# Will this change to a Trainium2 kernel pass its check?

The kernel runs 3 model parts in a row (switch, bloom560, glmedge) on the 8 cores of one Trainium2 chip. It is written with Tile and Bass and kept as a source tree under src/, which a build step joins into one file. The check builds it, runs it in the instruction-level simulator with the race detector on, and compares the outputs with a reference. The source before the change passes.

## The change

~~~diff
--- a/src/bloom560/mlp.py
+++ b/src/bloom560/mlp.py
@@ -2,6 +2,7 @@
 from src.bloom560.outproj import HALVES
 from src.common.columns import turned
 from src.common.kernel import ACTF
+from src.common.order import finished
 BANKS = ((None, 2, 7, 3), (4, 5, 6, 3))
 def up(k, side, ready=None):
     nc, a, pe, act, s = k.nc, k.a, k.pe, k.act, k.nc.scalar
@@ -49,11 +50,13 @@
     return done
 def round_partial(k, half, tick):
     k.pe.wait(k.nc.vector, tick)
-    return k.dve(k.nc.vector.tensor_copy((k.a.pp_0, k.a.pp_1)[half][:], k.a.bank((2, 7)[half])))
+    k.dve(k.nc.vector.tensor_copy((k.a.pp_0, k.a.pp_1)[half][:], k.a.bank((2, 7)[half])), by=2)
+    finished(k, k.dve, f"pp_{half}", before=1)
 def round_own(k, half, tick):
     lo, hi = HALVES[half]
     k.pe.wait(k.nc.vector, tick)
-    return k.dve(k.nc.vector.tensor_copy((k.a.y1b_0, k.a.y1b_1)[half][:], k.a.ps[:, lo:hi]))
+    k.dve(k.nc.vector.tensor_copy((k.a.y1b_0, k.a.y1b_1)[half][:], k.a.ps[:, lo:hi]), by=2)
+    finished(k, k.dve, f"y1b_{half}", before=1)
 def add_partial(k, half):
     lo, hi = HALVES[half]
     return k.pe(k.nc.tensor.matmul(k.a.ps[:, lo:hi], k.a.ident[:], (k.a.pr_0, k.a.pr_1)[half][:], start=False, stop=True, skip_group_check=True))
--- a/src/bloom560/sections.py
+++ b/src/bloom560/sections.py
@@ -42,7 +42,9 @@
         load.load_up(k, (3,))
         load.load_row_biases(k)
         load.load_down(k, range(4))
+        glm_load.load_gate(k, range(EARLIER))
         attention.attention(k)
+EARLIER = 3
 def project(k):
     nc = k.nc
     with section(
@@ -53,12 +55,10 @@
     ):
         touch(k, pe="wo2 wu2_0 wu2_1 wu2_2 wu2_3 wd2_0 wd2_1", act="hid2", dve="z3 h3t x3r")
         rest(k, "mix2")
-        glm_load.load_gate_up(k)
+        glm_load.load_gate(k, range(EARLIER, 8))
         outproj.begin(k)
         warm(k, 2, 4)
         ticks = outproj.project(k)
-        k.pe.wait(nc.sync, ticks[-1])
-        glm_load.load_down(k)
         ready = outproj.norm(k, ticks)
         finished(k, k.act, "h3t")
         finished(k, k.dve, "h3t")
@@ -69,13 +69,18 @@
         k.dve.wait(nc.tensor, kept)
         mlp.down(k, 0, 0, range(EARLY), gelu)
 EARLY = 6
+def load_on(k):
+    with section(k, "glm_loads"):
+        rest(k, "h3t")
+        glm_load.load_up(k)
+        glm_load.load_down(k)
 def neighbour(k):
     nc, v = k.nc, k.nc.vector
     with section(
         k, "bloom_neighbour",
-        pe="ps h3p hid2 hr2 wu2_0 wu2_1 wu2_2 wu2_3 wd2_0 wd2_1 wd2_2 wd2_3 part2 sum3",
+        pe="ps h3p hid2 hr2 wu2_0 wu2_1 wu2_2 wu2_3 wd2_0 wd2_1 wd2_2 wd2_3",
         act="colv w3u",
-        dve="ps colv w3g part2 x3r hid2",
+        dve="ps colv w3g",
     ):
         gate, up = glm_mlp.Fold(k, k.a.w3g), glm_mlp.Fold(k, k.a.w3u)
         gate.multiply(on_dve=True)
@@ -88,8 +93,8 @@
         finished(k, k.dve, "pq3")
         up.multiply(range(2))
         glm_front.add_kept(k, sums)
+        finished(k, k.dve, "part2", "x3r", "hid2", "hr2")
         mlp.round_partial(k, 0, mlp.down(k, 1, 0, range(4, FT), stop=True))
-        finished(k, k.dve, "pp_0")
         mlp.down(k, 1, 1, range(8), start=True)
 def rows(k):
     with section(
@@ -103,7 +108,7 @@
         finished(k, k.dve, "z4")
         up.multiply(range(2, 8))
         mlp.round_partial(k, 1, mlp.down(k, 1, 1, range(8, FT), stop=True))
-        finished(k, k.dve, "pp_1", "ps")
+        finished(k, k.dve, "ps")
         up.add(range(2), done=2)
         mlp.down(k, 0, 0, range(EARLY, FT))
 def feed(k):
@@ -114,7 +119,7 @@
     ):
         rest(k, "z4")
         mlp.round_own(k, 0, mlp.add_partial(k, 0))
-        finished(k, k.dve, "y1b_0", "ps")
+        finished(k, k.dve, "ps")
         glm_mlp.Fold(k, k.a.w3u).add(range(2, 8), done=8)
         mlp.down(k, 0, 1, range(10))
 
--- a/src/common/order.py
+++ b/src/common/order.py
@@ -13,8 +13,8 @@
             self.seen[engine] = tick
     def reset(self):
         self.n, self.seen = 0, {}
-def finished(k, counter, *names):
-    k.early.setdefault((counter.sem, counter.n), []).extend(getattr(k.a, x)[:] for x in names)
+def finished(k, counter, *names, before=0):
+    k.early.setdefault((counter.sem, counter.n - before), []).extend(getattr(k.a, x)[:] for x in names)
 @contextmanager
 def section(k, name, **uses):
     counters = dict(pe=k.pe, act=k.act, dve=k.dve, pool=k.pool)
--- a/src/common/warm.py
+++ b/src/common/warm.py
@@ -8,7 +8,7 @@
     for name in pe.split():
         nc.tensor.matmul(k.a.bank(bank)[0:1, 0:1], column(name), k.a.zeros[:, 0:1], start=True, stop=True)
     for names, eng, c, row in ((act, nc.scalar, k.act, 0), (dve, nc.vector, k.dve, 32)):
-        cells = [column(name) for name in names.split()] + [k.a.bank(spare)[row : row + 1, 0:1]]
+        cells = [column(name) for name in names.split()] + ([] if spare is None else [k.a.bank(spare)[row : row + 1, 0:1]])
         for cell in cells:
             rows = slice(0, 128) if cell.shape[0] == 128 else slice(row, row + 1)
             last = eng.activation(cell, k.a.zeros[rows, 0:1], ACTF.Copy) if eng is nc.scalar else eng.memset(cell, 0.0)
--- a/src/glmedge/front.py
+++ b/src/glmedge/front.py
@@ -1,5 +1,7 @@
 from src.common.kernel import ACTF, ALU
 from src.common.norm import mean_square
+from src.common.order import finished
+from src.common.warm import touch
 from src.bloom560.outproj import HALVES
 from src.glmedge.config import EPS, R
 def constants(k):
@@ -29,6 +31,7 @@
     for half, (c, tick) in enumerate(copied):
         c.wait(nc.tensor, tick)
         ticks.append(pe(nc.tensor.matmul(a.bank((6, 3)[half])[0:64, :], a.sum3[:], a.part2[:, 512 * half : 512 * half + 512], start=True, stop=True)))
+    finished(k, pe, "part2", "sum3")
     for half, (eng, c, copy) in enumerate(engines[::-1]):
         pe.wait(eng, ticks[half])
         c(copy(a.pq3[32:64, 512 * half : 512 * half + 512], a.bank((6, 3)[half])[32:64, :]))
@@ -40,6 +43,7 @@
         k.dve(v.tensor_tensor(a.x3r[0:32, lo:hi], a.bank((6, 3)[half])[0:32, :], a.x3r[0:32, lo:hi], op=ALU.add))
 def normalize(k):
     nc, a, v, s, dve, act = k.nc, k.a, k.nc.vector, k.nc.scalar, k.dve, k.act
+    touch(k, act="gate3 r3", dve="y1r z4", spare=None)
     for i, (lo, hi) in enumerate(HALVES):
         dve.wait(s, dve(v.tensor_tensor(a.y1r[0:32, lo:hi], a.x3r[0:32, lo:hi], a.prq3[0:32, lo:hi], op=ALU.add)))
         squared = act(mean_square(nc, s, a.gate3[0:32, 0:512], a.y1r[0:32, lo:hi], R, a.r3[0:32, i : i + 1]))
--- a/src/glmedge/load.py
+++ b/src/glmedge/load.py
@@ -1,10 +1,12 @@
-def load_gate_up(k):
-    st, a = k.stream, k.a
-    for name, tile in (("gate", a.w3g), ("up", a.w3u)):
-        w = k.ins[f"glmedge_w_{name}"][:, :].rearrange("(h p k) f -> h p k f", h=2, p=128)
-        for h in range(2):
-            for k0 in range(0, 8, 2):
-                st.load(tile, tile[:, h, k0 : k0 + 2, :], w[h, :, k0 : k0 + 2, :])
+def load_pieces(k, name, tile, pieces):
+    w = k.ins[f"glmedge_w_{name}"][:, :].rearrange("(h p k) f -> h p k f", h=2, p=128)
+    for i in pieces:
+        h, rows = i // 4, slice(2 * (i % 4), 2 * (i % 4) + 2)
+        k.stream.load(tile, tile[:, h, rows, :], w[h, :, rows, :])
+def load_gate(k, pieces):
+    load_pieces(k, "gate", k.a.w3g, pieces)
+def load_up(k):
+    load_pieces(k, "up", k.a.w3u, range(8))
 def load_down(k):
     w = k.ins["glmedge_w_down"][:, :].rearrange("(p k) f -> p k f", p=128)
     for i in range(6):
--- a/src/glmedge/mlp.py
+++ b/src/glmedge/mlp.py
@@ -59,8 +59,8 @@
             last = nc.tensor.matmul(out, a.hid3[:, m, :], a.wd3[:, m, cols], start=m == 0, stop=m == FT - 1)
         eng, c, copy = (nc.scalar, k.act, nc.scalar.copy) if n % 2 else (nc.vector, k.dve, nc.vector.tensor_copy)
         pe.wait(eng, pe(last))
-        c(copy(getattr(a, f"part3_{n}")[:], out))
-        finished(k, c, f"part3_{n}")
+        c(copy(getattr(a, f"part3_{n}")[:], out), by=2)
+        finished(k, c, f"part3_{n}", before=1)
 def rows(n):
     return slice(32 * (n // 2), 32 * (n // 2) + 16)
 def pieces(k):
@@ -75,6 +75,6 @@
     tick = k.pe(nc.tensor.matmul(total(k, n), a.same16[:], getattr(a, f"parts3_{n}")[:], start=False, stop=True))
     eng, c, copy = (nc.scalar, k.act, nc.scalar.copy) if n % 2 else (nc.vector, k.dve, nc.vector.tensor_copy)
     k.pe.wait(eng, tick)
-    c(copy(getattr(a, f"y2_{n}")[rows(n), :], total(k, n)))
-    finished(k, c, f"y2_{n}")
+    c(copy(getattr(a, f"y2_{n}")[rows(n), :], total(k, n)), by=2)
+    finished(k, c, f"y2_{n}", before=1)
 
--- a/src/glmedge/sections.py
+++ b/src/glmedge/sections.py
@@ -14,7 +14,6 @@
         bloom_mlp.down(k, 0, 1, range(10, FT))
         bloom_mlp.round_own(k, 1, bloom_mlp.add_partial(k, 1))
         finished(k, k.pe, "hid2", "pr_1", "wd2_2", "wd2_3")
-        finished(k, k.dve, "y1b_1")
         mlp.down(k, mlp.gate_up(k, turned))
 def finish(k):
     with section(k, "glm_sum", pe="ps same16 parts3_0 parts3_1 parts3_2 parts3_3 parts3_4 pick3 y1b_0 y1b_1", act="ps", dve="ps"):
--- a/src/schedule.py
+++ b/src/schedule.py
@@ -28,12 +28,13 @@
         outs = [a.h3p[:], a.prq3[0:32, :], a.pr_0[:], a.x4n[:], a.pr_1[:], *(every for _, every, _ in y0.moves() + y1.moves(0))]
         with relay(k, outs) as to:
             to.swap([(a.h3p[:], a.h3t[:])], y0.moves())
+            bloom.load_on(k)
             bloom.neighbour(k)
             to.swap([(a.prq3[0:32, :], a.pq3[32:64, :])])
             to.swap([(a.pr_0[:], a.pp_0[:])])
             bloom.rows(k)
+            to.gather(a.x4n[:], a.z4[1:32:2, :], repeat="R j f -> S (R j) f")
             to.swap([(a.pr_1[:], a.pp_1[:])])
-            to.gather(a.x4n[:], a.z4[1:32:2, :], repeat="R j f -> S (R j) f")
             bloom.feed(k)
             to.move(y1.moves(0))
         on_rank0(k, y0.store)
~~~

## Review

The diff changes finished() in src/common/order.py so that a tile is registered at counter.n minus before. This look follows from that hunk: how does section consume k.early, and what do by=2 and the counters do to the recorded tick?

~~~text
$ cat -n src/common/order.py | sed -n '1,60p'
1	from contextlib import contextmanager
2	class Counter:
3	    def __init__(self, tc, name, engine):
4	        self.sem, self.engine, self.n = tc.alloc_semaphore(name), engine, 0
5	        self.seen = {}
6	    def __call__(self, ins, by=1):
7	        ins.then_inc(self.sem, by)
8	        self.n += by
9	        return self.n
10	    def wait(self, engine, tick):
11	        if tick > self.seen.get(engine, 0):
12	            engine.wait_ge(self.sem, tick)
13	            self.seen[engine] = tick
14	    def reset(self):
15	        self.n, self.seen = 0, {}
16	def finished(k, counter, *names):
17	    k.early.setdefault((counter.sem, counter.n), []).extend(getattr(k.a, x)[:] for x in names)
18	@contextmanager
19	def section(k, name, **uses):
20	    counters = dict(pe=k.pe, act=k.act, dve=k.dve, pool=k.pool)
21	    for c in counters.values():
22	        c.reset()
23	    k.stream.reset()
24	    k.early, done = {}, {}
25	    with k.tc.tile_critical(name=name, done=done):
26	        yield
27	        for which, names in uses.items():
28	            c = counters[which]
29	            assert c.n, (name, which)
30	            done.setdefault((c.sem, c.n), []).extend(getattr(k.a, x)[:] for x in names.split())
31	        for key, tensors in (*k.early.items(), *k.stream.done.items()):
32	            done.setdefault(key, []).extend(tensors)
~~~

The lines showed section in src/common/order.py:24-32 turning k.early into done, keyed by semaphore and tick, merged with k.stream.done, and adding the section-end names at c.n. The diff puts load_on in a section of its own with streams only. Which sections exist around it, and what does the attention section declare as used while load_gate(range(3)) runs there?

~~~text
$ cat -n src/bloom560/sections.py | sed -n '1,80p'
1	from src.bloom560 import attention, front, load, mlp, outproj, prepare
2	from src.bloom560.config import FT
3	from src.common.kernel import ACTF
4	from src.common.norm import LN_EXP
5	from src.common.order import finished, section
6	from src.common.stream import rest
7	from src.common.warm import touch, warm
8	from src.glmedge import front as glm_front
9	from src.glmedge import load as glm_load
10	from src.glmedge import mlp as glm_mlp
11	from src.switch import combine
12	def begin(k):
13	    with section(
14	        k, "bloom_norm",
15	        pe="ps comb back_in ident z2 zeros vrows vquads wraw2 ba2 wext2 bx2",
16	        act="ps zeros y0b mv2 z2t",
17	        dve="ps y0b st2 mv2 z2 cols bias2",
18	    ):
19	        touch(k, pe="comb", act="z2t", dve="y0b z2")
20	        k.act.wait(k.nc.scalar, k.act(k.nc.scalar.activation(k.a.y0b[:, 767:768], k.a.zeros[:, 0:1], ACTF.Copy)))
21	        rest(k, "back")
22	        load.load_up(k, (2,))
23	        warm(k, 4, 4)
24	        ticks = combine.combine(k)
25	        summed = prepare.bias_sums(k)
26	        front.norm(k, *ticks)
27	        finished(k, k.dve, "z2t")
28	        prepare.biases(k, summed)
29	def attend(k):
30	    with section(
31	        k, "bloom_attention",
32	        pe="ps ident wqkv2 zall2_0 zall2_1 zall2_2 zall2_3 vt2 qa2 qb2 k2 p2 pt2 v2 nat2 zeros",
33	        act="ps zeros bias2 qa2 vt2 v2 s2 negm2 p2 pt2 mix2",
34	        dve="ps bias2 qa2 qb2 k2 v2 alibi2 negm2 s2 pt2 rec2 nat2 mix2",
35	        pool="pick3 sum3",
36	    ):
37	        glm_front.constants(k)
38	        touch(k, pe="wqkv2", act="qa2 vt2 v2 p2", dve="k2 qb2 s2 mix2")
39	        prepare.pad(k)
40	        warm(k, 3, 4)
41	        rest(k, "z2t")
42	        load.load_up(k, (3,))
43	        load.load_row_biases(k)
44	        load.load_down(k, range(4))
45	        attention.attention(k)
46	def project(k):
47	    nc = k.nc
48	    with section(
49	        k, "bloom_outproj",
50	        pe="ps zeros ones brow2 ident y0b got2 wo2 z3 hid2 wu2_0 wu2_1 wu2_2 wu2_3 wd2_0 wd2_1",
51	        act="ps zeros mv2 shift2 z3 colv hid2 cols",
52	        dve="ps st2 mv2 shift2 z3 colv x3r",
53	    ):
54	        touch(k, pe="wo2 wu2_0 wu2_1 wu2_2 wu2_3 wd2_0 wd2_1", act="hid2", dve="z3 h3t x3r")
55	        rest(k, "mix2")
56	        glm_load.load_gate_up(k)
57	        outproj.begin(k)
58	        warm(k, 2, 4)
59	        ticks = outproj.project(k)
60	        k.pe.wait(nc.sync, ticks[-1])
61	        glm_load.load_down(k)
62	        ready = outproj.norm(k, ticks)
63	        finished(k, k.act, "h3t")
64	        finished(k, k.dve, "h3t")
65	        for lo, _ in outproj.HALVES:
66	            biased = outproj.row_bias(k, 1, lo)
67	        kept = glm_front.keep_rows(k, k.pe(biased))
68	        gelu = mlp.up(k, 0, ready)
69	        k.dve.wait(nc.tensor, kept)
70	        mlp.down(k, 0, 0, range(EARLY), gelu)
71	EARLY = 6
72	def neighbour(k):
73	    nc, v = k.nc, k.nc.vector
74	    with section(
75	        k, "bloom_neighbour",
76	        pe="ps h3p hid2 hr2 wu2_0 wu2_1 wu2_2 wu2_3 wd2_0 wd2_1 wd2_2 wd2_3 part2 sum3",
77	        act="colv w3u",
78	        dve="ps colv w3g part2 x3r hid2",
79	    ):
80	        gate, up = glm_mlp.Fold(k, k.a.w3g), glm_mlp.Fold(k, k.a.w3u)
~~~

The hunk at src/glmedge/load.py uses k.stream.load, and section uses k.stream.reset and k.stream.done. This follows from those names: where is the stream class, and how does it count, wait and share semaphores?

~~~text
$ grep -rnE 'stream|Stream' src
src/bloom560/sections.py:6:from src.common.stream import rest
src/bloom560/load.py:2:    st, a, ins = k.stream, k.a, k.ins
src/bloom560/load.py:11:        k.stream.load(k.a.wo2, k.a.wo2[:, 4 * h : 4 * h + 4, :], w[:, 4 * h : 4 * h + 4, :])
src/bloom560/load.py:16:        k.stream.load(tile, tile[:], w[c, :, :, :])
src/bloom560/load.py:21:        k.stream.load(tile, tile[:], w[c, :, :, :])
src/bloom560/load.py:24:        k.stream.load(k.a.brow2, k.a.brow2[0:1, i, :], k.ins[f"bloom560_{name}"][:].unsqueeze(0))
src/switch/sections.py:7:from src.common.stream import landed, rest
src/switch/route.py:6:    g, st, a = k.ins["switch_gates"], k.stream, k.a
src/switch/front.py:11:    return dict.fromkeys(range(first, first + n), k.stream.load(k.a.x1all, k.a.x1all[:, first : first + n, :], x[:, i : i + n, :]))
src/switch/load.py:5:    st, a, pb = k.stream, k.a, k.ins["switch_pos_bias"]
src/switch/load.py:13:        k.stream.load(wo1, out, w[head, :, :, :])
src/switch/load.py:15:    k.stream.load(k.a.xo, k.a.xo[:], src(k.ins["switch_x"], k.pid_sp * (32 * D), (256 * D, 4), (D, 32), (1, D)))
src/switch/load.py:20:    return [k.stream.load(tile, tile[:, n * i : n * i + n, :], w[:, n * i : n * i + n, :]) for i in range(3)]
src/switch/qkv.py:12:    return {m: k.stream.load(a.w_raw, a.w_raw[:, m, :, :], ins[f"switch_w_{'qkv'[m]}"][:, :].rearrange("(p k) c -> p k c", p=128)) for m in names}
src/common/stream.py:2:class Stream:
src/common/stream.py:23:    k.stream.done.setdefault(ticket, []).extend(tensor[:] for tensor, _, _ in loads)
src/common/stream.py:29:    k.stream.load(getattr(k.a, name), k.a.first_column(name)[64:65, :], k.ins["bloom560_b_o"][0:1].unsqueeze(0))
src/common/order.py:23:    k.stream.reset()
src/common/order.py:31:        for key, tensors in (*k.early.items(), *k.stream.done.items()):
src/common/columns.py:2:from src.common.stream import bunch
src/common/columns.py:12:    a, st, ins = k.a, k.stream, k.ins
src/common/exchange.py:45:    with k.tc.collective(replica_groups=CORES, shared_outs=outs, sems=len(outs) + gathers, stream="swap") as cc:
src/common/kernel.py:5:from src.common.stream import Stream
src/common/kernel.py:12:        self.stream = Stream(tc)
src/common/kernel.py:17:        return self.stream.load(self.a.index, self.a.index[0:1, 0:1], self.nc.partition_id_tensor[0:1, 0:1].bitcast(I32))
src/glmedge/load.py:2:    st, a = k.stream, k.a
src/glmedge/load.py:11:        k.stream.load(k.a.wd3, k.a.wd3[:, i, :], w[:, i, :])
~~~

The attention section at src/bloom560/sections.py:30-36 declares no w3g, and the old project made sync wait for the last projection tick before the wd3 loads (lines 60-61). The grep placed the stream in src/common/stream.py. How does load number its DMA semaphores, and what does rest(k, "h3t") do at the head of load_on?

~~~text
$ cat -n src/common/stream.py | sed -n '1,40p'
1	RING = 12
2	class Stream:
3	    def __init__(self, tc):
4	        self.queue = tc.nc.sync
5	        self.ring = [tc.alloc_semaphore(f"load{i}") for i in range(RING)]
6	        self.next, self.counts, self.done = 0, [0] * RING, {}
7	    def reset(self):
8	        self.counts, self.done = [0] * RING, {}
9	    def load(self, tensor, out, in_):
10	        i = self.next
11	        self.next = (i + 1) % RING
12	        sem = self.ring[i]
13	        if self.counts[i]:
14	            self.queue.wait_ge(sem, self.counts[i])
15	        self.queue.dma_start(out=out, in_=in_).then_inc(sem, 16)
16	        self.counts[i] += 16
17	        self.done.setdefault((sem, self.counts[i]), []).append(tensor[:])
18	        return sem, self.counts[i]
19	def bunch(k, loads):
20	    for _, out, in_ in loads:
21	        k.nc.scalar.dma_start(out=out, in_=in_).then_inc(k.bunch, 16)
22	    ticket = k.bunch, 16 * len(loads)
23	    k.stream.done.setdefault(ticket, []).extend(tensor[:] for tensor, _, _ in loads)
24	    return ticket
25	def landed(engine, *tickets):
26	    for sem, count in tickets:
27	        engine.wait_ge(sem, count)
28	def rest(k, name):
29	    k.stream.load(getattr(k.a, name), k.a.first_column(name)[64:65, :], k.ins["bloom560_b_o"][0:1].unsqueeze(0))
~~~

The diff moves the first three w3g pieces earlier and the w3u and wd3 loads later, and drops part2 and sum3 from neighbour's pe list and part2, x3r and hid2 from its dve list, so their memory matters. The names come from the hunks. Where are these tiles placed, freed and shared with others?

~~~text
$ grep -rnE 'w3g|w3u|wd3|part2|sum3|x3r|hr2|gate3|y1r|h3t' src
src/bloom560/sections.py:35:        pool="pick3 sum3",
src/bloom560/sections.py:52:        dve="ps st2 mv2 shift2 z3 colv x3r",
src/bloom560/sections.py:54:        touch(k, pe="wo2 wu2_0 wu2_1 wu2_2 wu2_3 wd2_0 wd2_1", act="hid2", dve="z3 h3t x3r")
src/bloom560/sections.py:63:        finished(k, k.act, "h3t")
src/bloom560/sections.py:64:        finished(k, k.dve, "h3t")
src/bloom560/sections.py:76:        pe="ps h3p hid2 hr2 wu2_0 wu2_1 wu2_2 wu2_3 wd2_0 wd2_1 wd2_2 wd2_3 part2 sum3",
src/bloom560/sections.py:77:        act="colv w3u",
src/bloom560/sections.py:78:        dve="ps colv w3g part2 x3r hid2",
src/bloom560/sections.py:80:        gate, up = glm_mlp.Fold(k, k.a.w3g), glm_mlp.Fold(k, k.a.w3u)
src/bloom560/sections.py:87:        finished(k, k.act, "ps", "hid2", "cols", "part2", "pq3")
src/bloom560/sections.py:98:        act="colv w3u r3 gate3 y1r",
src/bloom560/sections.py:99:        dve="colv w3u x3r prq3 y1r r3",
src/bloom560/sections.py:101:        up = glm_mlp.Fold(k, k.a.w3u)
src/bloom560/sections.py:113:        dve="w3u colv",
src/bloom560/sections.py:118:        glm_mlp.Fold(k, k.a.w3u).add(range(2, 8), done=8)
src/bloom560/mlp.py:8:    x, ticks = (a.h3t, a.h3p)[side], []
src/bloom560/mlp.py:39:        picked.append(k.dve(v.tensor_copy(a.hr2[:, n * i : n * i + n, cols], a.hid2[:, FT * side + n * i : FT * side + n * i + n, 1:32:2])))
src/bloom560/mlp.py:47:            last = nc.tensor.matmul(out, a.hr2[:, m, :], w[:, m % 4, lo:hi], start=m < 4, stop=m >= FT - 4)
src/bloom560/plan.py:17:    **stack(A0 + 22_016, ("hid2", [32, 128], BF), ("h3t", [8, 128], BF), ("z3", [1024], BF)),
src/bloom560/outproj.py:47:            out, g, b = a.h3t[:, t, :], eight(a, "bloom560_g_m", t), eight(a, "bloom560_b_m", t)
src/schedule.py:30:            to.swap([(a.h3p[:], a.h3t[:])], y0.moves())
src/glmedge/sections.py:8:        pe="ps w3g w3u x4n x4 hid3 wd3 ident",
src/glmedge/sections.py:9:        act="ps gate3 x4",
src/glmedge/sections.py:10:        dve="ps gate3 hid3",
src/glmedge/mlp.py:37:    for i, w in enumerate((a.w3g, a.w3u)):
src/glmedge/mlp.py:48:                gate = act(s.activation(a.gate3[:, lo:hi], a.bank(3 + first // 4)[:, 0 : hi - lo], ACTF.Silu))
src/glmedge/mlp.py:51:                ticks.append(dve(v.tensor_tensor(hid[:, lo:hi], a.gate3[:, lo:hi], a.bank(5 + first // 4)[:, 0 : hi - lo], op=ALU.mult)))
src/glmedge/mlp.py:59:            last = nc.tensor.matmul(out, a.hid3[:, m, :], a.wd3[:, m, cols], start=m == 0, stop=m == FT - 1)
src/glmedge/front.py:9:    pool.wait(g, pool(g.memset(a.sum3[:], 0.0)))
src/glmedge/front.py:13:            last = ramp(a.sum3[:, 32 * side + 1 : 32 * side + 32 : 2], -1, -32 * q - 16 * side)
src/glmedge/front.py:19:        last = v.tensor_copy(a.x3r[0:32, lo:hi], a.ps[0:32, lo:hi])
src/glmedge/front.py:27:        copied.append((c, c(copy(a.part2[:, 512 * half : 512 * half + 512], a.bank(4 + half)))))
src/glmedge/front.py:31:        ticks.append(pe(nc.tensor.matmul(a.bank((6, 3)[half])[0:64, :], a.sum3[:], a.part2[:, 512 * half : 512 * half + 512], start=True, stop=True)))
src/glmedge/front.py:40:        k.dve(v.tensor_tensor(a.x3r[0:32, lo:hi], a.bank((6, 3)[half])[0:32, :], a.x3r[0:32, lo:hi], op=ALU.add))
src/glmedge/front.py:44:        dve.wait(s, dve(v.tensor_tensor(a.y1r[0:32, lo:hi], a.x3r[0:32, lo:hi], a.prq3[0:32, lo:hi], op=ALU.add)))
src/glmedge/front.py:45:        squared = act(mean_square(nc, s, a.gate3[0:32, 0:512], a.y1r[0:32, lo:hi], R, a.r3[0:32, i : i + 1]))
src/glmedge/front.py:53:    return dve(v.tensor_scalar_mul(a.z4[0:32, :], a.y1r[0:32, :], a.r3[0:32, 0:1]))
src/glmedge/plan.py:4:    **stack(W0 + 16_384, ("w3g", [2, 8, 768], BF), ("w3u", [2, 8, 768], BF), end=WU2),
src/glmedge/plan.py:5:    **stack(WO2, ("wd3", [6, 2048], BF), end=A0),
src/glmedge/plan.py:8:    **stack(A0 + 10_752, ("part2", [1024], BF), ("x3r", [1024], F32), ("pq3", [1024], BF), ("prq3", [1024], BF), ("hr2", [16, 32], BF), end=A0 + 22_016),
(45 lines in all)
~~~

w3g sits at W0 + 16_384 with w3u behind it, and wd3 at WO2, in src/glmedge/plan.py:4-5, and rest at src/common/stream.py:29 writes row 64 of the first column of h3t, which src/bloom560/mlp.py:8 hands to the up projection. The outproj pe list at src/bloom560/sections.py:50 does not name h3t. The name tile_critical comes from src/common/order.py:25: where do the library and documents define its waits and done?

~~~text
$ grep -rnE 'tile_critical|\bdone\b' docs
(library or docs, not printed)
~~~

The h3t question is still open: the outproj section declares it with finished at src/bloom560/sections.py:63-64 only. This look follows the mlp.up call at line 68 into the file of the first hunk: do the matmuls of side 0 read h3t on the tensor engine, and what do round_partial's ticks count?

~~~text
$ cat -n src/bloom560/mlp.py | sed -n '1,62p'
1	from src.bloom560.config import FT, KT
2	from src.bloom560.outproj import HALVES
3	from src.common.columns import turned
4	from src.common.kernel import ACTF
5	BANKS = ((None, 2, 7, 3), (4, 5, 6, 3))
6	def up(k, side, ready=None):
7	    nc, a, pe, act, s = k.nc, k.a, k.pe, k.act, k.nc.scalar
8	    x, ticks = (a.h3t, a.h3p)[side], []
9	    for g, number in enumerate(BANKS[side]):
10	        first = number is None
11	        out = [a.bank(3 + m)[:, 0:128] if first else a.bank(number)[:, 128 * m : 128 * m + 128] for m in range(4)]
12	        if (side, g) == (0, 3):
13	            act.wait(nc.tensor, ticks[0])
14	        steps = [(m, t) for m in range(4) for t in range(KT)]
15	        for m, t in sorted(steps, key=lambda step: step[1]) if first else steps:
16	            if first:
17	                ready[t][0].wait(nc.tensor, ready[t][1])
18	            w = getattr(a, f"wu2_{t // 2}")
19	            last = nc.tensor.matmul(out[m], w[:, t % 2, 512 * g + m : 512 * g + 512 : 4], x[:, t, :], start=t == 0, stop=t == KT - 1)
20	        pe.wait(s, pe(last))
21	        for m in range(4):
22	            last = s.activation(a.hid2[:, FT * side + 4 * g + m, :], out[m], ACTF.Gelu_apprx_tanh, bias=turned(a, "bloom560_b_up", 4 * m + g))
23	        ticks.append(act(last))
24	    return ticks
25	def down(k, side, half, tiles, ticks=None, start=False, stop=False):
26	    nc, a, (lo, hi) = k.nc, k.a, HALVES[half]
27	    out = a.bank((2, 7)[half]) if side else a.ps[:, lo:hi]
28	    for m in tiles:
29	        if ticks:
30	            k.act.wait(nc.tensor, ticks[m // 4])
31	        w = getattr(a, f"wd2_{m // 4}")
32	        last = nc.tensor.matmul(out, a.hid2[:, FT * side + m, :], w[:, m % 4, lo:hi], start=start and m == 0, stop=stop and m == FT - 1, skip_group_check=not side)
33	    return k.pe(last)
34	def pick_rows(k, side, ticks=None):
35	    v, a, picked, cols = k.nc.vector, k.a, [], slice(16 * side, 16 * side + 16)
36	    for i, tick in enumerate(ticks or [0]):
37	        n = 4 if ticks else FT
38	        k.act.wait(v, tick)
39	        picked.append(k.dve(v.tensor_copy(a.hr2[:, n * i : n * i + n, cols], a.hid2[:, FT * side + n * i : FT * side + n * i + n, 1:32:2])))
40	    return picked
41	def rows_down(k, picked):
42	    nc, a, done = k.nc, k.a, []
43	    for half, (lo, hi) in enumerate(HALVES):
44	        for m in range(FT):
45	            k.dve.wait(nc.tensor, picked[m // 4])
46	            out, w = a.bank(4 + half)[32 * (m % 4) : 32 * (m % 4) + 32, :], getattr(a, f"wd2_{m // 4}")
47	            last = nc.tensor.matmul(out, a.hr2[:, m, :], w[:, m % 4, lo:hi], start=m < 4, stop=m >= FT - 4)
48	        done.append(k.pe(last))
49	    return done
50	def round_partial(k, half, tick):
51	    k.pe.wait(k.nc.vector, tick)
52	    return k.dve(k.nc.vector.tensor_copy((k.a.pp_0, k.a.pp_1)[half][:], k.a.bank((2, 7)[half])))
53	def round_own(k, half, tick):
54	    lo, hi = HALVES[half]
55	    k.pe.wait(k.nc.vector, tick)
56	    return k.dve(k.nc.vector.tensor_copy((k.a.y1b_0, k.a.y1b_1)[half][:], k.a.ps[:, lo:hi]))
57	def add_partial(k, half):
58	    lo, hi = HALVES[half]
59	    return k.pe(k.nc.tensor.matmul(k.a.ps[:, lo:hi], k.a.ident[:], (k.a.pr_0, k.a.pr_1)[half][:], start=False, stop=True, skip_group_check=True))
~~~

mlp.py:8 and 19 do show tensor-engine reads of h3t in side 0, so the rest write in load_on needs an order after them. The documents' hits in programming-models/02-tile.md:118-160 describe sections with done. Does a section wait at entry or per instruction, and is a wait value of n-1 legal when the increment is two?

~~~text
$ cat -n docs/trainium-docs/programming-models/02-tile.md | sed -n '116,172p'
(library or docs, not printed)
~~~

The memory offsets of h3t, w3g, w3u and wd3 decide who else lies under the moved loads; plan.py held h3t behind hid2 in the stack from A0 + 22_016 and glmedge/plan.py ended the others at WU2 and A0. Which tensors of this plan overlap W0 + 16_384 to WU2, and WO2 to A0?

~~~text
$ cat -n src/bloom560/plan.py | sed -n '1,40p'
1	from src.common.arena import A0, BF, F32, W0, WO2, WQ2, WU2, stack
2	PLAN = {
3	    **{f"wu2_{c}": (WU2 + at, [2, 2048], BF) for c, at in enumerate((0, 8192, 24_576, 32_768))},
4	    **{f"wd2_{c}": (at, [4, 1024], BF) for c, at in enumerate((WU2 + 40_960, WU2 + 49_152, W0, W0 + 8192))},
5	    **stack(WO2, ("wo2", [8, 1024], BF)),
6	    **stack(WQ2, ("wraw2", [3, 6, 128], BF), ("wqkv2", [6, 3, 128], BF), end=A0),
7	    **stack(WU2 + 16_384, ("wext2", [3, 6, 128], BF), end=WU2 + 21_504),
8	    **stack(W0 + 40_960, ("s2", [2, 1024], F32), ("p2", [2, 1024], BF), ("pt2", [2, 1024], BF), end=W0 + 57_344),
9	    **stack(W0 + 57_344, ("alibi2", [2, 1024], F32), end=WU2),
10	    **stack(
11	        A0,
12	        ("y0b", [768], BF), ("z2", [768], BF), ("z2t", [4, 6, 32], BF), ("qa2", [1024], BF), ("qb2", [1024], BF), ("k2", [1024], BF),
13	        ("vt2", [1024], BF), ("v2", [8, 2, 65], BF), ("nat2", [4, 64], BF), end=A0 + 22_016,
14	    ),
15	    **stack(A0 + 22_016, *((f"zall2_{b}", [8, 6, 32], BF) for b in range(4)), ("mix2", [8, 128], BF), ("got2", [8, 128], BF)),
16	    **stack(A0 + 4608, ("h3p", [8, 128], BF), ("pp_0", [512], BF), ("pp_1", [512], BF), ("pr_0", [512], BF), ("pr_1", [512], BF), end=A0 + 22_016),
17	    **stack(A0 + 22_016, ("hid2", [32, 128], BF), ("h3t", [8, 128], BF), ("z3", [1024], BF)),
18	    **stack(A0 + 38_944, ("y1b_0", [512], BF), ("y1b_1", [512], BF), ("brow2", [2, 1024], BF), end=A0 + 45_088),
19	    **stack(
20	        A0 + 47_136,
21	        ("colv", [70], F32), ("ba2", [6], BF), ("bx2", [6], BF), ("negm2", [16], F32), ("rec2", [8], F32), ("bias2", [4], F32), ("st2", [4, 6], F32), ("mv2", [2], F32), ("shift2", [1], F32), end=A0 + 48_160,
22	    ),
23	}
~~~

For a section with done=, 02-tile.md:153 showed that Tile holds a body instruction until previous work on its tensors is over, and holds code after the section, where it depends on what the body does with a tile in done, until that tile's value is reached; :168 demands true values. h3t of plan.py:17 shares bytes with zall2 tiles of plan.py:15. Hazards open: rest over h3t against side-0 matmuls, the swap's send of h3t, the touches of y1r, z4, gate3, r3. What does the swap read, wait for and release?

~~~text
$ cat -n src/common/exchange.py | sed -n '1,70p'
1	from contextlib import contextmanager
2	from concourse import mybir
3	from concourse.replica_groups import get_cc_xor_peer_info
4	from src.common.arena import BF
5	from src.common.kernel import CORES
6	def exchange(k, parts, early=(), stored=None, then=None, moves=(), **pattern):
7	    n, sent = len(parts), k.nc.gpsimd.remote_dma_broadcast_local_sem_inc * len(parts)
8	    outs = [out for out, _ in parts] + [every for _, every, _ in (*early, *moves)]
9	    with k.tc.collective(replica_groups=CORES, shared_outs=outs, sems=len(outs) + 1) as cc:
10	        local, sems = cc.sems[0], cc.sems[1:]
11	        if early:
12	            send_to_rank0(k, cc, early, sems[n:])
13	        if stored:
14	            on_rank0(k, stored)
15	        for (out, in_), sem in zip(parts, sems):
16	            inc = cc.remote_dma_broadcast_einops(out, in_, remote_sem=sem, local_sem=local, **pattern)
17	            cc.wait_inc(sem, inc, acquire=[out])
18	        if then:
19	            then()
20	            send_to_rank0(k, cc, moves, sems[n + len(early) :])
21	        cc.wait_inc(local, sent, acquire_for_writing=[in_ for _, in_ in parts], block_collective=True)
22	class Relay:
23	    def __init__(self, k, cc):
24	        self.k, self.cc, self.sems = k, cc, list(cc.sems)
25	    def take(self, n):
26	        taken, self.sems = self.sems[:n], self.sems[n:]
27	        return taken
28	    def swap(self, pairs, moves=()):
29	        cc, sems = self.cc, self.take(len(pairs) + len(moves))
30	        for arm in self.k.tc.SwitchCoreId([mybir.EngineType.Pool], n=128):
31	            peer, back = (get_cc_xor_peer_info(x, 1, node_id_4=arm.node_id_4) for x in (arm.logical, arm.logical ^ 1))
32	            for (out, in_), sem in zip(pairs, sems):
33	                cc.remote_dma(out, in_, remote_sem=sem, pid=peer.peer_pid, routing_id=peer.peer_routing_id, dma_engine_mask=peer.peer_dma_mask)
34	            for (out, _), sem in zip(pairs, sems):
35	                cc.wait_inc(sem, back.peer_dma_mask.bit_count(), acquire=[out])
36	            move(cc, arm, moves, sems[len(pairs) :])
37	    def gather(self, out, in_, **pattern):
38	        local, sem = self.take(2)
39	        self.cc.wait_inc(sem, self.cc.remote_dma_broadcast_einops(out, in_, remote_sem=sem, local_sem=local, **pattern), acquire=[out])
40	        self.cc.wait_inc(local, self.k.nc.gpsimd.remote_dma_broadcast_local_sem_inc, acquire_for_writing=[in_], block_collective=True)
41	    def move(self, moves):
42	        send_to_rank0(self.k, self.cc, moves, self.take(len(moves)))
43	@contextmanager
44	def relay(k, outs, gathers=1):
45	    with k.tc.collective(replica_groups=CORES, shared_outs=outs, sems=len(outs) + gathers, stream="swap") as cc:
46	        yield Relay(k, cc)
47	def on_rank0(k, work, *engines):
48	    for arm in k.tc.SwitchCoreId([mybir.EngineType.SP, *engines], n=128):
49	        if arm.logical % 8 == 0:
50	            work()
51	def send_to_rank0(k, cc, moves, sems):
52	    for arm in k.tc.SwitchCoreId([mybir.EngineType.Pool], n=128):
53	        move(cc, arm, moves, sems)
54	def move(cc, arm, moves, sems):
55	    rank = arm.logical % 8
56	    if rank:
57	        peer = get_cc_xor_peer_info(arm.logical, rank, node_id_4=arm.node_id_4)
58	        for (part, _, place), sem in zip(moves, sems):
59	            cc.remote_dma(place(rank), part, remote_sem=sem, pid=peer.peer_pid, routing_id=peer.peer_routing_id, dma_engine_mask=peer.peer_dma_mask)
60	    else:
61	        masks = [get_cc_xor_peer_info(arm.logical ^ r, r, node_id_4=arm.node_id_4).peer_dma_mask for r in range(1, 8)]
62	        for (_, every, _), sem in zip(moves, sems):
63	            cc.wait_inc(sem, sum(mask.bit_count() for mask in masks), acquire=[every])
64	class Rows:
65	    def __init__(self, k, tiles, out):
66	        rows, at, self.k, self.parts = out[:, :].rearrange("(b r j) f -> b r j f", b=4, r=8), 0, k, []
67	        for tile in tiles:
68	            n = tile.shape[1]
69	            self.parts.append((tile, k.nc.dram_tensor(f"{tile.name}_all", [4, 8, 32, n], BF), rows[:, :, :, at : at + n]))
70	            at += n
~~~

The rest line at src/common/stream.py:29 writes through first_column, and normalize now touches gate3, r3, y1r and z4. Which bytes does first_column return, how does the warm touch use it, and where do the touched tiles lie?

~~~text
$ grep -rnE 'first_column|column\(|"y1r"|"z4"|"r3"|"gate3"|"cols"|def alloc|def bank|def stack' src
src/bloom560/sections.py:87:        finished(k, k.act, "ps", "hid2", "cols", "part2", "pq3")
src/bloom560/sections.py:103:        finished(k, k.dve, "z4")
src/bloom560/sections.py:115:        rest(k, "z4")
src/common/warm.py:7:    nc, column = k.nc, k.a.first_column
src/common/warm.py:9:        nc.tensor.matmul(k.a.bank(bank)[0:1, 0:1], column(name), k.a.zeros[:, 0:1], start=True, stop=True)
src/common/warm.py:11:        cells = [column(name) for name in names.split()] + [k.a.bank(spare)[row : row + 1, 0:1]]
src/common/arena.py:26:    def first_column(self, name):
src/common/arena.py:31:    def bank(self, b, n=1, dtype=F32):
src/common/arena.py:34:def stack(base, *items, end=BYTES):
src/common/stream.py:29:    k.stream.load(getattr(k.a, name), k.a.first_column(name)[64:65, :], k.ins["bloom560_b_o"][0:1].unsqueeze(0))
src/common/constants.py:7:    ("cols", [NT], F32),
src/glmedge/plan.py:7:    **stack(A0 + 1536, ("z4", [1024], BF)),
src/glmedge/plan.py:9:    **stack(A0 + 10_752, ("y1r", [1024], BF)),
src/glmedge/plan.py:11:    **stack(A0 + 30_208, ("hid3", [6, 128], BF), ("gate3", [768], F32), ("x4", [8, 128], BF), ("junk3", [512], BF), end=A0 + 38_400),
src/glmedge/plan.py:13:    **stack(A0 + 38_400, ("r3", [2], F32), end=A0 + 38_944),
~~~

The touch hunk in src/glmedge/front.py adds act writes of gate3 and r3 and dve writes of y1r and z4. Which engine orders of keep_rows, add_kept and normalize can meet these writes?

~~~text
$ cat -n src/glmedge/front.py | sed -n '14,54p'
14	        pool.wait(g, last)
15	def keep_rows(k, tick):
16	    v, a = k.nc.vector, k.a
17	    k.pe.wait(v, tick)
18	    for lo, hi in HALVES:
19	        last = v.tensor_copy(a.x3r[0:32, lo:hi], a.ps[0:32, lo:hi])
20	    return k.dve(last)
21	def sum_rows(k, parts, between):
22	    nc, a, pe, v, s = k.nc, k.a, k.pe, k.nc.vector, k.nc.scalar
23	    engines = ((v, k.dve, v.tensor_copy), (s, k.act, s.copy))
24	    copied, ticks = [], []
25	    for half, (eng, c, copy) in enumerate(engines):
26	        pe.wait(eng, parts[half])
27	        copied.append((c, c(copy(a.part2[:, 512 * half : 512 * half + 512], a.bank(4 + half)))))
28	    between()
29	    for half, (c, tick) in enumerate(copied):
30	        c.wait(nc.tensor, tick)
31	        ticks.append(pe(nc.tensor.matmul(a.bank((6, 3)[half])[0:64, :], a.sum3[:], a.part2[:, 512 * half : 512 * half + 512], start=True, stop=True)))
32	    for half, (eng, c, copy) in enumerate(engines[::-1]):
33	        pe.wait(eng, ticks[half])
34	        c(copy(a.pq3[32:64, 512 * half : 512 * half + 512], a.bank((6, 3)[half])[32:64, :]))
35	    return ticks
36	def add_kept(k, ticks):
37	    v, a = k.nc.vector, k.a
38	    for half, (lo, hi) in enumerate(HALVES):
39	        k.pe.wait(v, ticks[half])
40	        k.dve(v.tensor_tensor(a.x3r[0:32, lo:hi], a.bank((6, 3)[half])[0:32, :], a.x3r[0:32, lo:hi], op=ALU.add))
41	def normalize(k):
42	    nc, a, v, s, dve, act = k.nc, k.a, k.nc.vector, k.nc.scalar, k.dve, k.act
43	    for i, (lo, hi) in enumerate(HALVES):
44	        dve.wait(s, dve(v.tensor_tensor(a.y1r[0:32, lo:hi], a.x3r[0:32, lo:hi], a.prq3[0:32, lo:hi], op=ALU.add)))
45	        squared = act(mean_square(nc, s, a.gate3[0:32, 0:512], a.y1r[0:32, lo:hi], R, a.r3[0:32, i : i + 1]))
46	        act.wait(s, squared)
47	        if i == 0:
48	            first = squared
49	    act.wait(v, first)
50	    dve.wait(s, dve(v.tensor_scalar(a.r3[0:32, 0:1], a.r3[0:32, 0:1], EPS, None, op0=ALU.add)))
51	    act.wait(s, act(s.activation(a.r3[0:32, 1:2], a.r3[0:32, 1:2], ACTF.Ln, bias=a.r3[0:32, 0:1])))
52	    act.wait(v, act(s.activation(a.r3[0:32, 0:1], a.r3[0:32, 1:2], ACTF.Exp, scale=-0.5)))
53	    return dve(v.tensor_scalar_mul(a.z4[0:32, :], a.y1r[0:32, :], a.r3[0:32, 0:1]))
~~~

exchange.py:28-36 showed the swap passing no local semaphore to remote_dma and giving wait_inc acquire=[out] for the arrivals; its release of h3t was not shown. front.py:41-53 showed normalize; the grep pointed first_column to arena.py:26 without its body. The h3t hazard stands on the lines read: is the rest write of load_on ordered after the side-0 matmuls when the changed kernel runs?

## Verdict

1. load_on runs after the h3t swap is issued. Its first DMA is rest(k, "h3t"), which stream.py:29 aims at row 64 of the first column of h3t.
2. Before, the w3g and w3u loads stood in project behind rest(k, "mix2"), and the wd3 loads behind a sync wait for the last projection tick. No rest over h3t appears in the old sections that were read.
3. mlp.py:8 and 19 read h3t on the tensor engine in all four groups of up side 0. sections.py:50 does not list h3t under pe; lines 63-64 list it at the act and dve ticks after norm, ahead of up at line 68. By 02-tile.md:153 code after a section with done= is held, where it depends on what the body does with a tile in done, until that tile's value is reached, and :168 leaves true values to the kernel. The listed values of h3t therefore do not order the write after these matmul reads. The swap needs the same early ticks, so its completion likely adds none.
4. wd3 overlaps wo2, listed at the final pe tick, but these loads follow rest on the queue and do not protect it.
5. by=2 with before=1 gives a tick that only the copy's increment reaches: closed by order.py:6-9 and the diff. In front.py:44-53 the new y1r and z4 touches precede the writes on the same engine, with touch's own wait (warm.py:15) between them; r3 crosses engines behind act and dve waits.
6. Open: the release of the swap's send, the early w3g bytes against Switch tiles, and the ps listings. The h3t write against the matmul reads weighs most and comes out as a data race.

Forecast: data race.

## The check

~~~text
tile_stack_switch_bloom560_glmedge.py: 40 modules, 1930 lines
E   concourse.bass_interp.WorkerRaceCondition: Worker process crashed during simulation: 2 (exit code 1)
E   Worker 2 raised bass_rust.RaceCondition: Single-core race (core 1)
E   WRITE(timed_kernel/h3t_216) without proper synchronization with prior op READ(timed_kernel/h3t_216) which is PE instruction #1076, but this WRITE is only synchronized with PE instructions through #1070. The current op is SDMA packets on HWDGE queue of SP (qSPDynamicHW) engines 0 (#67 on engine 0).
E   Prior Instruction I-2567 :  PE Matmult out=[dt.float32@ps_set+3072:[[4096, 128], [1, 128]]] in=[dt.bfloat16@timed_kernel/h3t_216_set:[[1024, 128], [1, 128]], dt.bfloat16@timed_kernel/wu2_0_179_set+3:[[4096, 128], [4, 128]]] start_tensor_calc=True stop_tensor_calc=False tile_size=(128, 128) tile_position=(0, 0)  layer=timed_kernel
E   Current Instruction I-3129 :  SP DMACopy wait:S[DMAHOSTGEN2_88]>=32 out=[dt.bfloat16@timed_kernel/h3t_216_set+65536:[[1024, 1], [1, 1]]] in=[dt.bfloat16@bloom560_b_o_set:[[1, 1], [1, 1]]] queue=qSPDynamicHW mode=Copy oob_is_err=True cce_op=AluOpType.bypass single_packet=False ant_dge_precooked=True  update:S[load6]+=16 layer=timed_kernel
E   Prior READ AP: PhysicalAccessPattern(ap=[[1024, 128], [1, 128]], offset=0, dtype=dt.bfloat16, dynamic_ap_info=None, memref='timed_kernel/h3t_216', memsetref='timed_kernel/h3t_216_set', shape_register=None, bass_ap=None)
E   Current WRITE AP: PhysicalAccessPattern(ap=[[1024, 1], [1, 1]], offset=65536, dtype=dt.bfloat16, dynamic_ap_info=None, memref='timed_kernel/h3t_216', memsetref='timed_kernel/h3t_216_set', shape_register=None, bass_ap=None)
E   Shadow view of prior READ:1476
E   Shadow view of current WRITE:1527
E   Prior Instruction Traceback:
E     File "test_sim_stack_switch_bloom560_glmedge.py", line 1161, in test_tile_stack_switch_bloom560_glmedge
E       _rtest()
E     File "test_sim_stack_switch_bloom560_glmedge.py", line 867, in test_tile_stack_switch_bloom560_glmedge
E       _ret = tile_stack_switch_bloom560_glmedge_kernel(tc, ins, outs)
E     File "src/main.py:32, in tile_stack_switch_bloom560_glmedge_kernel
E       schedule__run(k)
E     File "src/schedule.py:27, in schedule__run
E       bloom560_sections__project(k)
E     File "src/bloom560/sections.py:68, in bloom560_sections__project
E       gelu = bloom560_mlp__up(k, 0, ready)
E     File "src/bloom560/mlp.py:20, in bloom560_mlp__up
E       last = nc.tensor.matmul(out[m], w[:, t % 2, 512 * g + m : 512 * g + 512 : 4], x[:, t, :], start=t == 0, stop=t == bloom560_config__KT - 1)
E   Current Instruction Traceback:
E     File "test_sim_stack_switch_bloom560_glmedge.py", line 1161, in test_tile_stack_switch_bloom560_glmedge
E       _rtest()
E     File "test_sim_stack_switch_bloom560_glmedge.py", line 867, in test_tile_stack_switch_bloom560_glmedge
E       _ret = tile_stack_switch_bloom560_glmedge_kernel(tc, ins, outs)
E     File "src/main.py:32, in tile_stack_switch_bloom560_glmedge_kernel
E       schedule__run(k)
E     File "src/schedule.py:31, in schedule__run
E       bloom560_sections__load_on(k)
E     File "src/bloom560/sections.py:74, in bloom560_sections__load_on
E       common_stream__rest(k, "h3t")
E     File "src/common/stream.py:29, in common_stream__rest
E       k.stream.load(getattr(k.a, name), k.a.first_column(name)[64:65, :], k.ins["bloom560_b_o"][0:1].unsqueeze(0))
E     File "src/common/stream.py:15, in load
E       self.queue.dma_start(out=out, in_=in_).then_inc(sem, 16)
E   caused by RuntimeError: in instruction I-3129: OpDebugInfo(OpDebugInfoData { op_name: None, tensorizer_id: None, filename: Some("tile_stack_switch_bloom560_glmedge.py"), lineno: Some(92), bass_funcname: Some("common_stream__Stream.load"), kernel_name: Some("test_tile_stack_switch_bloom560_glmedge:timed_kernel"), 
1 failed
~~~

## Finding the cause

The check named the race: the rest DMA writes h3t at row 64 with tensor-engine order only through #1070, while matmul #1076 of side 0 reads it. Listing h3t under pe might also hold back the swap that reads it. Does tile.py say whether a later reader waits for all values under which a tile is listed?

~~~text
$ grep -rnE 'done=|finished when all|listed value|under several keys' lib/concourse
(library or docs, not printed)
~~~

The race is settled by the message; the section bodies after it were not seen in the changed tree. This look follows load_on at src/bloom560/sections.py:72 and its neighbours. Where does the tensor engine tick after mlp.up in project, and what else in these sections reads h3t?

~~~text
$ cat -n src/bloom560/sections.py | sed -n '47,126p'
47	EARLIER = 3
48	def project(k):
49	    nc = k.nc
50	    with section(
51	        k, "bloom_outproj",
52	        pe="ps zeros ones brow2 ident y0b got2 wo2 z3 hid2 wu2_0 wu2_1 wu2_2 wu2_3 wd2_0 wd2_1",
53	        act="ps zeros mv2 shift2 z3 colv hid2 cols",
54	        dve="ps st2 mv2 shift2 z3 colv x3r",
55	    ):
56	        touch(k, pe="wo2 wu2_0 wu2_1 wu2_2 wu2_3 wd2_0 wd2_1", act="hid2", dve="z3 h3t x3r")
57	        rest(k, "mix2")
58	        glm_load.load_gate(k, range(EARLIER, 8))
59	        outproj.begin(k)
60	        warm(k, 2, 4)
61	        ticks = outproj.project(k)
62	        ready = outproj.norm(k, ticks)
63	        finished(k, k.act, "h3t")
64	        finished(k, k.dve, "h3t")
65	        for lo, _ in outproj.HALVES:
66	            biased = outproj.row_bias(k, 1, lo)
67	        kept = glm_front.keep_rows(k, k.pe(biased))
68	        gelu = mlp.up(k, 0, ready)
69	        k.dve.wait(nc.tensor, kept)
70	        mlp.down(k, 0, 0, range(EARLY), gelu)
71	EARLY = 6
72	def load_on(k):
73	    with section(k, "glm_loads"):
74	        rest(k, "h3t")
75	        glm_load.load_up(k)
76	        glm_load.load_down(k)
77	def neighbour(k):
78	    nc, v = k.nc, k.nc.vector
79	    with section(
80	        k, "bloom_neighbour",
81	        pe="ps h3p hid2 hr2 wu2_0 wu2_1 wu2_2 wu2_3 wd2_0 wd2_1 wd2_2 wd2_3",
82	        act="colv w3u",
83	        dve="ps colv w3g",
84	    ):
85	        gate, up = glm_mlp.Fold(k, k.a.w3g), glm_mlp.Fold(k, k.a.w3u)
86	        gate.multiply(on_dve=True)
87	        gate.add()
88	        mlp.pick_rows(k, 0)
89	        gelu = mlp.up(k, 1)
90	        nc.scalar.preload_act_table_set(LN_EXP)
91	        sums = glm_front.sum_rows(k, mlp.rows_down(k, mlp.pick_rows(k, 1, gelu)), lambda: mlp.down(k, 1, 0, range(4), gelu, start=True))
92	        finished(k, k.act, "ps", "hid2", "cols", "part2", "pq3")
93	        finished(k, k.dve, "pq3")
94	        up.multiply(range(2))
95	        glm_front.add_kept(k, sums)
96	        finished(k, k.dve, "part2", "x3r", "hid2", "hr2")
97	        mlp.round_partial(k, 0, mlp.down(k, 1, 0, range(4, FT), stop=True))
98	        mlp.down(k, 1, 1, range(8), start=True)
99	def rows(k):
100	    with section(
101	        k, "bloom_rows",
102	        pe="ps hid2 wd2_1 wd2_2 wd2_3",
103	        act="colv w3u r3 gate3 y1r",
104	        dve="colv w3u x3r prq3 y1r r3",
105	    ):
106	        up = glm_mlp.Fold(k, k.a.w3u)
107	        glm_front.normalize(k)
108	        finished(k, k.dve, "z4")
109	        up.multiply(range(2, 8))
110	        mlp.round_partial(k, 1, mlp.down(k, 1, 1, range(8, FT), stop=True))
111	        finished(k, k.dve, "ps")
112	        up.add(range(2), done=2)
113	        mlp.down(k, 0, 0, range(EARLY, FT))
114	def feed(k):
115	    with section(
116	        k, "bloom_mlp",
117	        pe="ps ident hid2 pr_0 wd2_0 wd2_1 wd2_2",
118	        dve="w3u colv",
119	    ):
120	        rest(k, "z4")
121	        mlp.round_own(k, 0, mlp.add_partial(k, 0))
122	        finished(k, k.dve, "ps")
123	        glm_mlp.Fold(k, k.a.w3u).add(range(2, 8), done=8)
124	        mlp.down(k, 0, 1, range(10))
~~~

The grep of tile.py's kind did not show whether a reader waits for every listed value. Lines 48-76 of src/bloom560/sections.py showed mlp.up reading h3t before load_on rewrites it, with no sync wait in project. Does a sync wait on the tick of the last side-0 matmul, without a new listing of h3t, order the rest write?

The race detector names the rest DMA of load_on (sections.py:74, stream.py:29), which writes row 64 of the first column of h3t while PE matmul #1076 of mlp.up side 0 (mlp.py:20) may still read it; the write is ordered only after PE #1070. h3t is listed at the act and dve ticks of lines 63-64, before mlp.up at line 68, and the pe list at line 52 omits it. The change added the write and removed the sync wait on PE from project. A sync wait on k.pe.n right after mlp.up covers the reads of up on the queue that issues the write. It leaves the listed ticks of h3t alone, so the swap, which also needs h3t, gains no wait through them.

~~~diff
--- a/src/bloom560/sections.py
+++ b/src/bloom560/sections.py
@@ -66,6 +66,7 @@
             biased = outproj.row_bias(k, 1, lo)
         kept = glm_front.keep_rows(k, k.pe(biased))
         gelu = mlp.up(k, 0, ready)
+        k.pe.wait(nc.sync, k.pe.n)
         k.dve.wait(nc.tensor, kept)
         mlp.down(k, 0, 0, range(EARLY), gelu)
 EARLY = 6
~~~

The kernel likely passes: the rest write then follows every side-0 matmul that mlp.up issues, through the wait on the sync engine. A second race, in code that the stopped run did not reach, remains possible, since the other edits of the change were only partly read.

~~~text
tile_stack_switch_bloom560_glmedge.py: 40 modules, 1931 lines
Relative error of output 0 in the simulator: 4.141e-03
Relative error of output 1 in the simulator: 6.897e-03
Relative error of output 2 in the simulator: 7.866e-03
1 passed
~~~

## Why

In the changed src/bloom560/sections.py, load_on calls rest(k, "h3t"), whose DMA on the SP queue writes row 64 of the first column of h3t. The side-0 matmuls of mlp.up, called in project, read h3t. The section of project lists h3t at act and dve ticks taken before mlp.up, and its pe list omits it. The check raised RaceCondition on core 1: the write was synchronized with PE through #1070, while the prior read was #1076. Adding only k.pe.wait(nc.sync, k.pe.n) right after mlp.up made the check pass; no run tried a pe listing of h3t. In these runs, h3t ticks taken before its side-0 matmul reads did not order a later DMA write over it, whereas a sync wait on the PE tick after those reads did.

Read before the verdict: src/common/order.py:1-60, src/bloom560/sections.py:1-80, src/common/stream.py:1-40, src/bloom560/mlp.py:1-62, docs/trainium-docs/programming-models/02-tile.md:116-172, src/bloom560/plan.py:1-40, src/common/exchange.py:1-70, src/glmedge/front.py:14-54.
